# Will this change to a Trainium2 kernel pass its check?

The kernel runs 3 model parts in a row (gemma270, modernb, openelm) on the 8 cores of one Trainium2 chip. It is written with Tile and Bass and kept as a source tree under src/, which a build step joins into one file. The check builds it, runs it in the instruction-level simulator with the race detector on, and compares the outputs with a reference. The source before the change passes.

## The change

~~~diff
--- a/src/common/consts.py
+++ b/src/common/consts.py
@@ -53,7 +53,7 @@
     return pieces
 def gain_columns(core, rows, first, last):
     n = last - first
-    ps = core.arena.bank(7, [n], BF16)
+    ps = core.arena.bank(6, [n], BF16)
     core.nc.tensor.transpose(ps[:, 0:n], rows[0:n], core.tile("ident")[0:n, 0:n])
     core.nc.vector.tensor_copy(core.tile("gains")[:, first:last], ps[:, 0:n])
 def affine(core, out, src, scale, shift):
--- a/src/common/core.py
+++ b/src/common/core.py
@@ -1,4 +1,5 @@
 from src.common.acttable import ActTable
+from src.common.warm import Warm
 class Core:
     def __init__(self, tc, ins, outs, arena, scratch):
         self.tc, self.nc, self.ins, self.outs, self.arena, self.scratch = tc, tc.nc, ins, outs, arena, scratch
@@ -7,6 +8,7 @@
         self.gathered = {}
         self.columns = {}
         self.act = ActTable(self)
+        self.warm = Warm(self)
     def tile(self, name):
         return self.arena.tile(name)
     def tmp(self, tag, shape, dtype, bufs=2):
--- a/src/common/norms.py
+++ b/src/common/norms.py
@@ -20,13 +20,14 @@
     sq = core.tmp(tag, [P, *shape], BF16)
     core.nc.scalar.activation(sq[:], src, ACT.Square)
     return sq
-def rms(core, sums, x, shape, n, eps):
-    column_sums(core, sums, squares(core, x, shape), shape[0])
+def rms(core, sums, x, shape, n, eps, gap=0):
+    last = column_sums(core, sums, squares(core, x, shape), shape[0])
+    core.warm.fill(last, gap)
     return rstd(core, sums, n, eps)
 def rms_scale(core, out, x, gains, sums, n, eps):
     shape = x.shape[1:]
     z = core.tmp("work_a", [P, *shape], F32)
     core.nc.vector.tensor_tensor(z[:], x[:], gains, ALU.mult)
-    r = rms(core, sums, x[:], shape, n, eps)
+    r = rms(core, sums, x[:], shape, n, eps, 800)
     core.nc.vector.tensor_tensor(out[:], z[:], r[:].unsqueeze(1).to_broadcast([P, *shape]), ALU.mult)
 
--- /dev/null
+++ b/src/common/warm.py
@@ -0,0 +1,18 @@
+from src.common.hw import BANK_F32
+from src.common.order import after
+BANK = 7
+COLUMN_NS = 0.5
+class Warm:
+    def __init__(self, core):
+        self.core = core
+        self.out = None
+    def fill(self, last, ns):
+        core = self.core
+        zeros = core.tile("zeros")
+        if self.out is None:
+            self.out = core.arena.bank(BANK, [BANK_F32])
+            core.nc.vector.memset(zeros[:], 0.0)
+        for _ in range(round(ns / COLUMN_NS / BANK_F32)):
+            mm = core.nc.tensor.matmul(self.out[:, 0:BANK_F32], core.tile("ident")[:], zeros[:], start=True, stop=True)
+            after(core, mm, last)
+
--- a/src/gemma270/config.py
+++ b/src/gemma270/config.py
@@ -15,12 +15,12 @@
         self.key_tiles = size // 16
         self.hidden_step = hidden_step
         self.score_banks, self.turn_banks, self.mix_bank = banks["scores"], banks["turn"], banks["mix"]
-        self.out_bank, self.sum_bank = banks["out"], banks["sums"]
-A = Group("A", 0, 64, 4, scores=(4, 5), turn=(0, 7), mix=6, out=3, sums=3)
-B = Group("B", 64, 96, 2, scores=(4, 5, 6, 7), turn=(0, 1), mix=2, out=2, sums=1)
+        self.out_bank, self.sum_bank, self.query_banks = banks["out"], banks["sums"], banks["queries"]
+A = Group("A", 0, 64, 4, scores=(4, 5), turn=(0, 1), mix=6, out=3, sums=3, queries=(6,))
+B = Group("B", 64, 96, 2, scores=(4, 5, 6), turn=(0, 1), mix=2, out=2, sums=1, queries=(6, 2))
 GROUPS = (A, B)
 HIDDEN_BANKS = (0, 1)
-KEY_BANK, VALUE_BANK, QUERY_BANKS = 4, 5, (6, 7)
+KEY_BANK, VALUE_BANK = 4, 5
 G_A, G_QN, G_KN, G_A2, G_M, G_M2 = 0, 10, 14, 18, 28, 38
 def gain_row(ins, name, first, count):
     return ins[f"gemma270_{name}"].rearrange("l (k p) -> (l k) p", p=128), first, count, 1
--- a/src/gemma270/ffn.py
+++ b/src/gemma270/ffn.py
@@ -8,7 +8,7 @@
         self.acc, self.sums = output_bank(core, g)
         self.last = self.product = None
     def add(self):
-        add_normed(self.core, self.g, self.acc, self.sums, G_M2 + 5 * self.i, self.core.tile(f"g{self.i}.eps2{self.g.tag}"))
+        add_normed(self.core, self.g, self.acc, self.sums, self.last, G_M2 + 5 * self.i, self.core.tile(f"g{self.i}.eps2{self.g.tag}"))
     def down(self, f):
         core, s, n = self.core, f"g{self.i}.", self.g.size
         hid, w = core.tile(s + "hid" + self.g.tag), core.stream[f"{s}w_down{f // 4}"]
--- a/src/gemma270/plan.py
+++ b/src/gemma270/plan.py
@@ -2,7 +2,7 @@
 from src.common.hw import BF16, F32, I32
 from src.common.stream import rows_of
 from src.gemma270.config import A, DIM_TILES, GROUPS, HIDDEN_TILES, LAYERS, TOKENS
-STAGES = ["g0.preA", "g0.preB", "g0.attA", "g0.attB", "g0.outA", "g0.outB", "g0.ffnA", "g0.postA", "g1.preA", "g0.ffnB"]
+STAGES = ["g0.preA", "g0.preB", "g0.attA", "g0.outA", "g0.ffnA", "g0.attB", "g0.outB", "g0.postA", "g1.preA", "g0.ffnB"]
 STAGES += ["g1.attA", "g1.preB", "g1.outA", "g1.ffnA", "g1.attB", "g1.postA", "g1.outB", "g1.ffnB", "g1.postB"]
 def buffers():
     n = TOKENS
@@ -24,7 +24,7 @@
         for g in GROUPS:
             s, t, m = f"g{i}.", g.tag, g.size
             early = "load" if i == 0 else "g0.ffnA"
-            end = "ffn" + t
+            end = "attB" if g is A else "ffnB"
             b += [
                 Buf(s + "h" + t, [DIM_TILES, m], BF16, s + "pre" + t, s + "pre" + ("B" if i == 0 else t)),
                 Buf(s + "k" + t, [2, m], BF16, s + "pre" + t, s + "att" + t),
--- a/src/gemma270/project.py
+++ b/src/gemma270/project.py
@@ -8,11 +8,13 @@
     bank = core.arena.bank(g.out_bank, [DIM_TILES * n])
     own = g.sum_bank == g.out_bank
     return view(bank, DIM_TILES, n), bank[:, DIM_TILES * n : (DIM_TILES + 1) * n] if own else None
-def add_normed(core, g, ps, sums, first_gain, plus=None):
+def add_normed(core, g, ps, sums, last, first_gain, plus=None):
     n, x, v = g.size, core.tile("g.x" + g.tag), core.nc.vector
     shape = [P, DIM_TILES, n]
     sums = core.arena.bank(g.sum_bank, [n])[:, 0:n] if sums is None else sums
-    norms.column_sums(core, sums, norms.squares(core, ps, [DIM_TILES, n]), DIM_TILES)
+    core.warm.fill(last, 500)
+    done = norms.column_sums(core, sums, norms.squares(core, ps, [DIM_TILES, n]), DIM_TILES)
+    core.warm.fill(done, 1500)
     z = core.tmp("work_a", shape, F32)
     v.tensor_tensor(z[:], ps, core.gain_block(first_gain, DIM_TILES, n), ALU.mult)
     r = norms.rstd(core, sums, DIM, EPS, plus=plus)
@@ -23,8 +25,8 @@
     m, w = core.tile(s + "mix" + g.tag), core.stream[s + "w_o"]
     ps, sums = output_bank(core, g)
     for o in range(DIM_TILES):
-        chain(core, ps[:, o, :], [(w[:, 2 * a + e, cols(o)], m[:, e, a, :]) for a in range(4) for e in range(2)])
-    add_normed(core, g, ps, sums, G_A2 + 5 * i)
+        last = chain(core, ps[:, o, :], [(w[:, 2 * a + e, cols(o)], m[:, e, a, :]) for a in range(4) for e in range(2)])
+    add_normed(core, g, ps, sums, last, G_A2 + 5 * i)
     x, h, r, plus = (core.tile(t + g.tag) for t in ("g.x", s + "h2", s + "r2", s + "eps2"))
     core.nc.vector.tensor_tensor(h[:], x[:], core.gain_block(G_M + 5 * i, DIM_TILES, n), ALU.mult)
     sums = core.arena.bank(g.sum_bank, [n])[:, 0:n]
--- a/src/gemma270/qkv.py
+++ b/src/gemma270/qkv.py
@@ -4,7 +4,7 @@
 from src.common.hw import ACT
 from src.common.matmul import chain, cols, project
 from src.common.order import as_written
-from src.gemma270.config import DIM, DIM_TILES, EPS, G_A, G_KN, G_QN, GROUPS, HEAD, KEY_BANK, QUERY_BANKS, VALUE_BANK
+from src.gemma270.config import DIM, DIM_TILES, EPS, G_A, G_KN, G_QN, GROUPS, HEAD, KEY_BANK, VALUE_BANK
 def tables(core, i, kinds="kq"):
     s = f"g{i}."
     cos, sin = core.tile("g.cos"), core.tile("g.sin")
@@ -39,7 +39,7 @@
     heads = 512 // (2 * n)
     c, sn = (core.tile(f"{s}q{x}")[:, :, g.cols] for x in "cs")
     for j, first in enumerate(range(0, 4, heads)):
-        ps = core.arena.bank(QUERY_BANKS[j], [heads * 2 * n])[:, 0 : heads * 2 * n].rearrange("p (h e n) -> p h e n", h=heads, e=2)
+        ps = core.arena.bank(g.query_banks[j], [heads * 2 * n])[:, 0 : heads * 2 * n].rearrange("p (h e n) -> p h e n", h=heads, e=2)
         for a in range(heads):
             for e in range(2):
                 done = project(core, ps[:, a, e, :], core.stream[s + "w_q"], cols(2 * (first + a) + e), h, DIM_TILES)
--- a/src/modernb/attend.py
+++ b/src/modernb/attend.py
@@ -5,20 +5,20 @@
 from src.modernb.config import KEY_TILES, PAIRS
 def scores(core, a):
     q, keys = core.tile("m.q"), core.tile("m.keys")
-    ps = core.arena.bank(a % 4, [512])
+    ps = core.arena.bank(a % 3, [512])
     pick = keys[:, :, a, :].rearrange("p r (j i) -> p j r i", i=16)
     core.nc.tensor.matmul(ps[:, 0:512], q[:, a].rearrange("p s n -> p (s n)"), pick, start=True, stop=False)
     core.nc.tensor.matmul(ps[:, 0:512], core.tile("ident")[:], core.tile("m.mask")[:], start=False, stop=True)
     return ps[:, 0:512]
 def mix(core, a, p):
     nc, vals, out = core.nc, core.tile("m.vals"), core.tile("m.mix")
-    ps = view(core.arena.bank(4 + a % 2, [512], BF16), KEY_TILES, P)
+    ps = view(core.arena.bank(3 + a % 2, [512], BF16), KEY_TILES, P)
     for j in range(KEY_TILES):
         nc.tensor.transpose(ps[:, j, :], p[:, cols(j)], core.tile("ident")[:])
     pt = core.tmp("turned", [P, KEY_TILES, P], BF16)
     copy = nc.vector.tensor_copy if a % 2 else nc.scalar.copy
     copy(pt[:], ps)
-    ps = core.arena.bank(6 + a % 2, [P])
+    ps = core.arena.bank(5 + a % 2, [P])
     chain(core, ps[:, 0:P], [(vals[:, j, cols(a)], pt[:, j, :]) for j in range(KEY_TILES)])
     for half, copy in enumerate((nc.vector.tensor_copy, nc.scalar.copy)):
         rows = slice(64 * half, 64 * half + 64)
--- a/src/modernb/output.py
+++ b/src/modernb/output.py
@@ -4,7 +4,7 @@
 from src.modernb.config import DIM_TILES, TOKENS
 def send(core):
     nc, y, rows = core.nc, core.tile("m.y"), core.tile("m.y_rows")
-    ps = view(core.arena.bank(7, [768], BF16), DIM_TILES, 128)
+    ps = view(core.arena.bank(6, [768], BF16), DIM_TILES, 128)
     for k in range(DIM_TILES):
         nc.tensor.transpose(ps[0:TOKENS, k, :], y[:, k, :], core.tile("ident")[:])
     nc.vector.tensor_copy(rows[:], ps[0:TOKENS].rearrange("p k f -> p (k f)"))
--- a/src/modernb/qkv.py
+++ b/src/modernb/qkv.py
@@ -33,7 +33,7 @@
     nc.gpsimd.memset(q[:], 0.0)
     with as_written(core, "PE"):
         take(core)
-        layer_norm(core, h, core.tile("m.x"), core.tile("m.x"), G_A, (6, 7))
+        layer_norm(core, h, core.tile("m.x"), core.tile("m.x"), G_A, (6, 5))
         a, b, _ = turned(core, 0, w["m.w_k"], h, 1.0)
         nc.vector.tensor_tensor(k[:], a[:], b[:], ALU.add)
         flat = lambda t: t.rearrange("p r k n -> p r (k n)")
--- a/src/openelm/attend.py
+++ b/src/openelm/attend.py
@@ -22,7 +22,7 @@
     pt, pt_new = core.tile("o.pt"), core.tile("o.pt_new")
     own = core.tmp("o_own", [P, SEQS], BF16)
     nc.vector.tensor_scalar(own[0:ROWS], core.tile("owner")[0:ROWS, 0:SEQS], p[:, PAST : PAST + 1], None, ALU.mult)
-    ts = view(core.arena.bank(7, [SLOTS * ROWS]), SLOTS, ROWS)
+    ts = view(core.arena.bank(0, [SLOTS * ROWS]), SLOTS, ROWS)
     for j in range(SLOTS):
         nc.tensor.matmul(ts[0:KEY_PARTS, j, :], p[:, j * KEY_PARTS : (j + 1) * KEY_PARTS], ident, start=True, stop=True)
     nc.vector.tensor_copy(pt[:], ts[0:KEY_PARTS])
--- a/src/openelm/cache.py
+++ b/src/openelm/cache.py
@@ -6,7 +6,7 @@
     return 64 * len(PAIRS[n])
 def key_columns(core, n):
     nc, past, keys = core.nc, core.stream["o.k_past"], core.tile("o.keys")
-    ps = view(core.arena.bank(4 + n % 4, [1024], BF16), SLOTS, KEY_PARTS)
+    ps = view(core.arena.bank(4 + n % 3, [1024], BF16), SLOTS, KEY_PARTS)
     for half, (c, k) in enumerate(PAIRS[n]):
         for j in range(SLOTS):
             out = ps[64 * half : 64 * half + 64, j, :]
--- a/src/openelm/ffn.py
+++ b/src/openelm/ffn.py
@@ -10,7 +10,7 @@
     ex = Exchange(core, [parts], 1)
     first = 0
     for f, m in enumerate(HIDDEN):
-        ps = view(core.arena.bank(4 + f, [2 * ALL_SEQS]), 2, ALL_SEQS)
+        ps = view(core.arena.bank((4, 5, 6, 0)[f], [2 * ALL_SEQS]), 2, ALL_SEQS)
         for j, name in enumerate(("o.w_gate", "o.w_up")):
             chain(core, ps[0:m, j, :], [(w[name][:, k, first : first + m], h[:, k]) for k in range(DIM_TILES)])
         g = core.tmp("act", [P, ALL_SEQS], BF16)
--- a/src/schedule.py
+++ b/src/schedule.py
@@ -18,6 +18,7 @@
         Buf("gains", [88], F32, "load", "end"),
         Buf("ident", [128], BF16, "load", "end"),
         Buf("ones", [128], BF16, "load", "end"),
+        Buf("zeros", [512], BF16, "load", "end"),
         Buf("head_ones", [128], BF16, "load", "end"),
         Buf("turn", [128], BF16, "late", "end"),
         Buf("owner", [4], BF16, "late", "end"),
@@ -80,10 +81,13 @@
     second_layer(core, first)
 def first_layer(core):
     g_attend.attend(core, 0, A)
-    g_attend.attend(core, 0, B)
     g_project.project_out(core, 0, A)
+    ffn = Ffn(core, 0, A).run(0, 8)
+    with behind(core, ffn.last):
+        g_attend.attend(core, 0, B)
+    ffn.run(8, 16)
     g_project.project_out(core, 0, B)
-    Ffn(core, 0, A).run(0, 16).add()
+    ffn.add()
     core.ex = g_qkv.exchange(core, 1)
     g_qkv.tables(core, 1)
     g_qkv.keys_values(core, 1, A, core.ex)
~~~

## Review

The diff moves banks, reorders the stages of layer 0 and adds filler matmuls. What order do first_layer and second_layer issue after line 80, and what runs outside gemma?

~~~text
$ cat -n src/schedule.py | sed -n '80,159p'
80	    second_layer(core, first)
81	def first_layer(core):
82	    g_attend.attend(core, 0, A)
83	    g_attend.attend(core, 0, B)
84	    g_project.project_out(core, 0, A)
85	    g_project.project_out(core, 0, B)
86	    Ffn(core, 0, A).run(0, 16).add()
87	    core.ex = g_qkv.exchange(core, 1)
88	    g_qkv.tables(core, 1)
89	    g_qkv.keys_values(core, 1, A, core.ex)
90	    g_qkv.queries(core, 1, A)
91	    return Ffn(core, 0, B).run(0, 16)
92	def second_layer(core, before):
93	    before.add()
94	    with behind(core, before.last):
95	        g_attend.attend(core, 1, A)
96	    g_qkv.keys_values(core, 1, B, core.ex)
97	    core.ex.close()
98	    g_project.project_out(core, 1, A)
99	    g_qkv.queries(core, 1, B)
100	    ffn = Ffn(core, 1, A).run(0, 16)
101	    with behind(core, ffn.last):
102	        g_attend.attend(core, 1, B)
103	    ffn.add()
104	    g_output.finish(core, A)
105	    g_project.project_out(core, 1, B)
106	    ffn = Ffn(core, 1, B).run(0, 16)
107	    with behind(core, ffn.product):
108	        g_output.send(core, A, (4, 5))
109	    ffn.add()
110	    g_output.finish(core, B)
111	    g_output.store(core, A)
112	def run(tc, stack, ins, outs):
113	    arena = Arena(tc, stack, buffers(), STAGES)
114	    scratch = stack.enter_context(tc.sbuf_pool(name="scratch", bufs=2))
115	    core = core_module.Core(tc, ins, outs, arena, scratch)
116	    core.stream = Stream(core)
117	    begin(core)
118	    gemma(core)
119	    weights = o_plan.weights(core.ins)
120	    last = m_qkv.qkv(core)
121	    with behind(core, *last):
122	        for n in range(5):
123	            o_cache.key_columns(core, n)
124	    core.stream.hold(core.tile("m.keys"), core.tile("m.vals"))
125	    core.stream.run([*o_plan.cache(core)[1:], *weights])
126	    m_attend.attend(core)
127	    g_output.send(core, B, (0, 1))
128	    m_project.project_out(core)
129	    m_ffn.ffn(core)
130	    o_cache.value_rows(core)
131	    o_qkv.take(core)
132	    o_qkv.qkv(core)
133	    m_output.send(core)
134	    core.nc.gpsimd.memset(core.tile("o.q")[:], 0.0)
135	    o_qkv.place(core)
136	    o_attend.attend(core)
137	    o_project.project_out(core)
138	    g_output.store(core, B)
139	    m_output.store(core)
140	    o_ffn.ffn(core)
141	    o_output.finish(core)
~~~

Where is each buffer placed, and how do the stage names given to Buf decide who shares bytes?

~~~text
$ cat -n src/common/arena.py | sed -n '1,80p'
1	from src.common.hw import BANK_BYTES, BANK_F32, BF16, F32, P, width
2	SBUF_BYTES = 207 * 1024
3	SCRATCH_BYTES = 29 * 1024
4	class Buf:
5	    def __init__(self, name, shape, dtype, first, last, parts=P):
6	        self.name, self.shape, self.dtype, self.first, self.last, self.parts = name, list(shape), dtype, first, last, parts
7	        size = width(dtype)
8	        for n in shape:
9	            size *= n
10	        self.bytes = -(-size // 32) * 32
11	        self.offset = None
12	def lay_out(bufs, stages):
13	    order = {s: i for i, s in enumerate(stages)}
14	    top, done = 0, []
15	    for b in sorted(bufs, key=lambda b: -b.bytes):
16	        lo, hi = order[b.first], order[b.last]
17	        assert lo <= hi, b.name
18	        near = sorted((d for d in done if order[d.first] <= hi and order[d.last] >= lo), key=lambda d: d.offset)
19	        at = 0
20	        for d in near:
21	            if at + b.bytes <= d.offset:
22	                break
23	            at = max(at, d.offset + d.bytes)
24	        b.offset = at
25	        done.append(b)
26	        top = max(top, at + b.bytes)
27	    return top
28	class Arena:
29	    def __init__(self, tc, stack, bufs, stages):
30	        self.bufs = {b.name: b for b in bufs}
31	        assert len(self.bufs) == len(bufs)
32	        self.fixed = lay_out(bufs, stages)
33	        self.ring_bytes = (SBUF_BYTES - SCRATCH_BYTES - self.fixed) // 64 * 64
34	        print("bytes: fixed", self.fixed, "ring", self.ring_bytes)
35	        assert self.ring_bytes > 0
36	        self.sbuf = stack.enter_context(tc.sbuf_pool(name="arena", bufs=1))
37	        self.psum = stack.enter_context(tc.psum_pool(name="banks", bufs=1))
38	        self.at = 0
39	        self.count = 0
40	        self.tiles = {}
41	    def tile(self, name):
42	        if name not in self.tiles:
43	            b = self.bufs[name]
44	            self.tiles[name] = self.sbuf.tile([b.parts, *b.shape], b.dtype, name=f"a_{b.name}", tag=f"a_{b.name}", offset=b.offset)
45	        return self.tiles[name]
46	    def chunk(self, name, shape, dtype=BF16, parts=P):
47	        size = width(dtype)
48	        for n in shape:
49	            size *= n
50	        size = -(-size // 64) * 64
51	        if self.at + size > self.ring_bytes:
52	            self.at = 0
53	        at, self.at = self.at, self.at + size
54	        return self.sbuf.tile([parts, *shape], dtype, name=f"w_{name}", tag=f"w_{name}", offset=self.fixed + at)
55	    def bank(self, first, shape, dtype=F32, parts=P):
56	        size = width(dtype)
57	        for n in shape:
58	            size *= n
59	        banks = -(-size // BANK_BYTES)
60	        assert first + banks <= 8
61	        self.count += 1
62	        whole = self.psum.tile([P, banks * BANK_F32 * 4 // width(dtype)], dtype, name=f"b{first}_{self.count}", tag=f"b{first}_{self.count}", offset=first * BANK_BYTES)
63	        return whole
64	def view(tile, *dims, parts=P, start=0):
65	    n = 1
66	    for d in dims:
67	        n *= d
68	    flat = tile[0:parts, start : start + n]
69	    if len(dims) == 1:
70	        return flat
71	    names = "abcd"[: len(dims)]
72	    return flat.rearrange(f"p ({' '.join(names)}) -> p {' '.join(names)}", **dict(zip(names, dims)))
~~~

Tiles are placed at fixed offsets by stage spans, and line 62 opens a fresh tile per call at a fixed bank offset, so a Warm tile kept in bank 7 would clash with a bank 7 user issued while it is still in use. Which calls of bank( exist over src?

~~~text
$ grep -rnE 'bank\(|BANK|[Bb]anks|_bank' src
src/modernb/norm.py:4:def layer_norm(core, out, x, xb, first_gain, banks):
src/modernb/norm.py:8:    sums = core.arena.bank(banks[0], [TOKENS])[:, 0:TOKENS]
src/modernb/norm.py:12:    sums = core.arena.bank(banks[1], [TOKENS])[:, 0:TOKENS]
src/modernb/output.py:7:    ps = view(core.arena.bank(7, [768], BF16), DIM_TILES, 128)
src/modernb/project.py:8:    ps = view(core.arena.bank(0, [384]), DIM_TILES, TOKENS)
src/modernb/ffn.py:9:        ps = view(core.arena.bank(3 + f % 4, [2 * TOKENS]), 2, TOKENS)
src/modernb/ffn.py:15:    ps = view(core.arena.bank(0, [384]), DIM_TILES, TOKENS)
src/modernb/attend.py:8:    ps = core.arena.bank(a % 4, [512])
src/modernb/attend.py:15:    ps = view(core.arena.bank(4 + a % 2, [512], BF16), KEY_TILES, P)
src/modernb/attend.py:21:    ps = core.arena.bank(6 + a % 2, [P])
src/modernb/load.py:11:    ps = view(core.arena.bank(3, [2 * TOKENS], BF16), 2, TOKENS)
src/modernb/qkv.py:16:    ps = view(core.arena.bank(bank, [384]), DIM_TILES, TOKENS)
src/modernb/qkv.py:24:    ps2 = view(core.arena.bank(bank + 1, [384]), DIM_TILES, TOKENS)
src/modernb/qkv.py:41:        ps = core.arena.bank(2, [1024])
src/common/arena.py:1:from src.common.hw import BANK_BYTES, BANK_F32, BF16, F32, P, width
src/common/arena.py:37:        self.psum = stack.enter_context(tc.psum_pool(name="banks", bufs=1))
src/common/arena.py:55:    def bank(self, first, shape, dtype=F32, parts=P):
src/common/arena.py:59:        banks = -(-size // BANK_BYTES)
src/common/arena.py:60:        assert first + banks <= 8
src/common/arena.py:62:        whole = self.psum.tile([P, banks * BANK_F32 * 4 // width(dtype)], dtype, name=f"b{first}_{self.count}", tag=f"b{first}_{self.count}", offset=first * BANK_BYTES)
src/common/consts.py:56:    ps = core.arena.bank(7, [n], BF16)
src/common/hw.py:7:BANK_BYTES = 2048
src/common/hw.py:8:BANK_F32 = 512
src/gemma270/config.py:10:    def __init__(self, tag, first, size, hidden_step, **banks):
src/gemma270/config.py:17:        self.score_banks, self.turn_banks, self.mix_bank = banks["scores"], banks["turn"], banks["mix"]
src/gemma270/config.py:18:        self.out_bank, self.sum_bank = banks["out"], banks["sums"]
src/gemma270/config.py:22:HIDDEN_BANKS = (0, 1)
src/gemma270/config.py:23:KEY_BANK, VALUE_BANK, QUERY_BANKS = 4, 5, (6, 7)
src/gemma270/output.py:7:def send(core, g, banks):
src/gemma270/output.py:12:        ps = view(core.arena.bank(banks[s], [640], BF16), DIM_TILES, 128)
src/gemma270/project.py:6:def output_bank(core, g):
src/gemma270/project.py:8:    bank = core.arena.bank(g.out_bank, [DIM_TILES * n])
src/gemma270/project.py:9:    own = g.sum_bank == g.out_bank
src/gemma270/project.py:14:    sums = core.arena.bank(g.sum_bank, [n])[:, 0:n] if sums is None else sums
src/gemma270/project.py:24:    ps, sums = output_bank(core, g)
src/gemma270/project.py:30:    sums = core.arena.bank(g.sum_bank, [n])[:, 0:n]
src/gemma270/ffn.py:3:from src.gemma270.config import DIM_TILES, G_M2, HIDDEN_BANKS, HIDDEN_TILES
src/gemma270/ffn.py:4:from src.gemma270.project import add_normed, output_bank
src/gemma270/ffn.py:8:        self.acc, self.sums = output_bank(core, g)
src/gemma270/ffn.py:22:            ps = core.arena.bank(HIDDEN_BANKS[t // step % 2], [step * 2 * n])[:, 0 : step * 2 * n].rearrange("p (f j n) -> p f j n", f=step, j=2)
(72 lines in all)
~~~

Which buffers of the gemma plan end at attB, outB or ffnA, and who is live where once the stages move?

~~~text
$ cat -n src/gemma270/plan.py | sed -n '1,80p'
1	from src.common.arena import Buf
2	from src.common.hw import BF16, F32, I32
3	from src.common.stream import rows_of
4	from src.gemma270.config import A, DIM_TILES, GROUPS, HIDDEN_TILES, LAYERS, TOKENS
5	STAGES = ["g0.preA", "g0.preB", "g0.attA", "g0.attB", "g0.outA", "g0.outB", "g0.ffnA", "g0.postA", "g1.preA", "g0.ffnB"]
6	STAGES += ["g1.attA", "g1.preB", "g1.outA", "g1.ffnA", "g1.attB", "g1.postA", "g1.outB", "g1.ffnB", "g1.postB"]
7	def buffers():
8	    n = TOKENS
9	    b = [
10	        Buf("g.x_rows", [2, 640], BF16, "load", "load", parts=80),
11	        Buf("g.turn_rows", [2, 2, 128], BF16, "load", "load", parts=80),
12	        Buf("g.cos", [n], F32, "load", "g1.preA"),
13	        Buf("g.sin", [n], F32, "load", "g1.preA"),
14	        Buf("g.key_pos", [256], I32, "load", "g0.preB"),
15	        Buf("g.mask", [256], BF16, "g0.preB", "g1.attB"),
16	        Buf("g.y", [DIM_TILES, n], BF16, "g1.postA", "m.out"),
17	    ]
18	    for g in GROUPS:
19	        b.append(Buf("g.x" + g.tag, [DIM_TILES, g.size], F32, "load", "g1.post" + g.tag))
20	        b.append(Buf("g.y_rows" + g.tag, [2, 640], BF16, "g1.postA", "m.out", parts=g.size // 2))
21	    for i in range(LAYERS):
22	        for kind in ("qc", "qs", "kc", "ks"):
23	            b.append(Buf(f"g{i}.{kind}", [2, n], F32, f"g{i}.preA" if i == 0 else "g0.ffnA", f"g{i}.preB"))
24	        for g in GROUPS:
25	            s, t, m = f"g{i}.", g.tag, g.size
26	            early = "load" if i == 0 else "g0.ffnA"
27	            end = "ffn" + t
28	            b += [
29	                Buf(s + "h" + t, [DIM_TILES, m], BF16, s + "pre" + t, s + "pre" + ("B" if i == 0 else t)),
30	                Buf(s + "k" + t, [2, m], BF16, s + "pre" + t, s + "att" + t),
31	                Buf(s + "v" + t, [256], BF16, s + "pre" + t, s + "att" + t, parts=m),
32	                Buf(s + "q" + t, [2, g.blocks, 4, 32], BF16, s + "pre" + t, s + "att" + t),
33	                Buf(s + "qsq" + t, [2, g.blocks, 4, 32], BF16, s + "pre" + t, s + "att" + t),
34	                Buf(s + "rq" + t, [g.blocks], F32, s + "att" + t, s + "att" + t),
35	                Buf(s + "keys" + t, [8, 2, m], BF16, early, s + "attB"),
36	                Buf(s + "vals" + t, [g.key_tiles, 256], BF16, early, s + "attB"),
37	                Buf(s + "mix" + t, [2, 4, m], BF16, s + "att" + t, s + "out" + t),
38	                Buf(s + "h2" + t, [DIM_TILES, m], BF16, s + "out" + t, s + end),
39	                Buf(s + "r2" + t, [m], F32, s + "out" + t, s + end),
40	                Buf(s + "eps2" + t, [m], F32, s + "out" + t, f"g{i}.postA" if g is A else "g1.postB" if i else "g1.preB"),
41	                Buf(s + "hid" + t, [HIDDEN_TILES, m], BF16, s + "ffn" + t, s + end),
42	            ]
43	    return b
44	def weights(ins, i):
45	    w = lambda name: ins[f"gemma270_{name}"][i]
46	    s = f"g{i}."
47	    loads = [
48	        (s + "w_k", rows_of(w("w_k"), 5), [5, 256]),
49	        (s + "w_v", rows_of(w("w_v"), 5), [5, 256]),
50	        (s + "w_q", rows_of(w("w_q"), 5), [5, 1024]),
51	        (s + "w_o", rows_of(w("w_o"), 8), [8, 640]),
52	    ]
53	    for c in range(4):
54	        cols = slice(512 * c, 512 * c + 512)
55	        loads.append((f"{s}w_gate{c}", rows_of(w("w_gate")[:, cols], 5), [5, 512]))
56	        loads.append((f"{s}w_up{c}", rows_of(w("w_up")[:, cols], 5), [5, 512]))
57	        loads.append((f"{s}w_down{c}", rows_of(w("w_down")[cols, :], 4), [4, 640]))
58	    return loads
~~~

The listing of 72 lines stopped inside src/gemma270; plan.py lines 23 to 41 give the spans that the reorder moves, with h2A, r2A and hidA now ending at attB. Which remaining bank requests in gemma270 use which bank?

~~~text
$ grep -rnE '\.bank\(|_banks?\b|_BANKS?\b|banks\[' src/gemma270
src/gemma270/config.py:17:        self.score_banks, self.turn_banks, self.mix_bank = banks["scores"], banks["turn"], banks["mix"]
src/gemma270/config.py:18:        self.out_bank, self.sum_bank = banks["out"], banks["sums"]
src/gemma270/config.py:22:HIDDEN_BANKS = (0, 1)
src/gemma270/config.py:23:KEY_BANK, VALUE_BANK, QUERY_BANKS = 4, 5, (6, 7)
src/gemma270/output.py:12:        ps = view(core.arena.bank(banks[s], [640], BF16), DIM_TILES, 128)
src/gemma270/project.py:6:def output_bank(core, g):
src/gemma270/project.py:8:    bank = core.arena.bank(g.out_bank, [DIM_TILES * n])
src/gemma270/project.py:9:    own = g.sum_bank == g.out_bank
src/gemma270/project.py:14:    sums = core.arena.bank(g.sum_bank, [n])[:, 0:n] if sums is None else sums
src/gemma270/project.py:24:    ps, sums = output_bank(core, g)
src/gemma270/project.py:30:    sums = core.arena.bank(g.sum_bank, [n])[:, 0:n]
src/gemma270/ffn.py:3:from src.gemma270.config import DIM_TILES, G_M2, HIDDEN_BANKS, HIDDEN_TILES
src/gemma270/ffn.py:4:from src.gemma270.project import add_normed, output_bank
src/gemma270/ffn.py:8:        self.acc, self.sums = output_bank(core, g)
src/gemma270/ffn.py:22:            ps = core.arena.bank(HIDDEN_BANKS[t // step % 2], [step * 2 * n])[:, 0 : step * 2 * n].rearrange("p (f j n) -> p f j n", f=step, j=2)
src/gemma270/attend.py:21:        ps = core.arena.bank(g.score_banks[core.scores % len(g.score_banks)], [size])
src/gemma270/attend.py:35:        ps = view(core.arena.bank(g.turn_banks[core.turns % 2], [512], BF16), 4, P)
src/gemma270/attend.py:41:    ps = view(core.arena.bank(g.mix_bank, [256]), 2, P)
src/gemma270/load.py:14:        got = view(core.arena.bank(half, [480], BF16), 2 * len(tiles), 80)
src/gemma270/load.py:25:        got = view(core.arena.bank(2 + j, [160], BF16), 2, 80)
src/gemma270/qkv.py:7:from src.gemma270.config import DIM, DIM_TILES, EPS, G_A, G_KN, G_QN, GROUPS, HEAD, KEY_BANK, QUERY_BANKS, VALUE_BANK
src/gemma270/qkv.py:22:        norms.rms_scale(core, h, x, core.gain_block(G_A + 5 * i, DIM_TILES, n), core.arena.bank(g.sum_bank, [n])[:, 0:n], DIM, EPS)
src/gemma270/qkv.py:23:        ps = view(core.arena.bank(KEY_BANK, [2 * n]), 2, n)
src/gemma270/qkv.py:26:        ps_v = core.arena.bank(VALUE_BANK, [256])
src/gemma270/qkv.py:28:        sums = core.arena.bank(g.sum_bank, [n])[:, 0:n]
src/gemma270/qkv.py:42:        ps = core.arena.bank(QUERY_BANKS[j], [heads * 2 * n])[:, 0 : heads * 2 * n].rearrange("p (h e n) -> p h e n", h=heads, e=2)
src/gemma270/qkv.py:55:    sums = core.arena.bank(g.sum_bank, [g.blocks])
~~~

Which openelm lines place PSUM tiles and in which banks?

~~~text
$ grep -rnE '\.bank\(|bank|norm.*\(|sums' src/openelm
src/openelm/output.py:9:    total = core.arena.bank(0, [288])
src/openelm/output.py:17:        ps = view(core.arena.bank(1 + half, [768], BF16), 6, 128)
src/openelm/project.py:15:    ps = view(core.arena.bank(1, [36]), DIM_TILES, SEQS)
src/openelm/project.py:23:    r = norms.rms(core, core.arena.bank(2, [SEQS])[:, 0:SEQS], x2, [DIM_TILES, SEQS], DIM, EPS)
src/openelm/ffn.py:13:        ps = view(core.arena.bank(4 + f, [2 * ALL_SEQS]), 2, ALL_SEQS)
src/openelm/ffn.py:20:    ps = view(core.arena.bank(3, [DIM_TILES * ALL_SEQS]), DIM_TILES, ALL_SEQS)
src/openelm/cache.py:9:    ps = view(core.arena.bank(4 + n % 4, [1024], BF16), SLOTS, KEY_PARTS)
src/openelm/attend.py:14:    ps = core.arena.bank(5, [1024])
src/openelm/attend.py:20:    softmax.normalize(core, [p[:]], inv)
src/openelm/attend.py:25:    ts = view(core.arena.bank(7, [SLOTS * ROWS]), SLOTS, ROWS)
src/openelm/attend.py:29:    new = core.arena.bank(4, [ROWS])
src/openelm/attend.py:35:    ps = view(core.arena.bank(3, [COUPLES * 8]), COUPLES, 8)
src/openelm/qkv.py:11:    r = norms.rms(core, core.arena.bank(0, [SEQS])[:, 0:SEQS], x[:], [HALF_TILES, SEQS], 768, EPS)
src/openelm/qkv.py:22:    ps = view(core.arena.bank(1, [24]), 8, SEQS)
src/openelm/qkv.py:28:    vs = core.arena.bank(2, [192])
src/openelm/qkv.py:37:    sq = norms.squares(core, raw[:], [24], tag="sq")
src/openelm/qkv.py:38:    sums = core.arena.bank(3, [24])
src/openelm/qkv.py:39:    nc.tensor.matmul(sums[:, 0:24], core.tile("head_ones")[:], sq[:], start=True, stop=True)
src/openelm/qkv.py:40:    r = norms.rstd(core, sums[:, 0:24], HEAD, EPS, tag="rstd")
src/openelm/qkv.py:44:    turned = core.arena.bank(4, [24])
~~~

In the listings and the diff, each bank 7 number seen outside Warm is one that the diff moves; attend.py indexes score_banks by a running counter. With B's score banks cut to three, how many score tiles does one attention block hold at once?

~~~text
$ cat -n src/gemma270/attend.py | sed -n '1,75p'
1	from src.common import softmax
2	from src.common.arena import view
3	from src.common.hw import BF16, P
4	from src.common.matmul import chain
5	from src.gemma270.config import A, B
6	from src.gemma270.qkv import row_scales
7	BANK_KEYS = 512
8	def key_tile(j):
9	    return (A, j) if j < A.key_tiles else (B, j - A.key_tiles)
10	def scores(core, i, g, b):
11	    s = f"g{i}."
12	    q = core.tile(s + "q" + g.tag)[:, :, b - g.first_block]
13	    n = 256 * (b + 1)
14	    out = []
15	    for first in range(0, n, BANK_KEYS):
16	        size = min(BANK_KEYS, n - first)
17	        masked = first + size == n
18	        owner, j = key_tile(first // P)
19	        keys = core.tile(s + "keys" + owner.tag)
20	        pick = lambda e: keys[:, :, e, 16 * j : 16 * j + size // 8].rearrange("p r (j i) -> p j r i", i=16)
21	        ps = core.arena.bank(g.score_banks[core.scores % len(g.score_banks)], [size])
22	        core.scores += 1
23	        for e in range(2):
24	            core.nc.tensor.matmul(ps[:, 0:size], q[:, e].rearrange("p h q -> p (h q)"), pick(e), start=e == 0, stop=e == 1 and not masked)
25	        if masked:
26	            core.nc.tensor.matmul(ps[:, size - 256 : size], core.tile("ident")[:], core.tile("g.mask")[:], start=False, stop=True)
27	        out.append(ps[:, 0:size])
28	    return out
29	def mix(core, i, g, b, p):
30	    nc, s = core.nc, f"g{i}."
31	    tiles = 2 * (b + 1)
32	    pt = core.tmp("turned", [P, 10, P], BF16)
33	    for first in range(0, tiles, 4):
34	        size = min(4, tiles - first)
35	        ps = view(core.arena.bank(g.turn_banks[core.turns % 2], [512], BF16), 4, P)
36	        for j in range(size):
37	            nc.tensor.transpose(ps[:, j, :], p[:, (first + j) * P : (first + j + 1) * P], core.tile("ident")[:])
38	        copy = nc.vector.tensor_copy if core.turns % 2 else nc.scalar.copy
39	        copy(pt[:, first : first + size, :], ps[:, 0:size, :])
40	        core.turns += 1
41	    ps = view(core.arena.bank(g.mix_bank, [256]), 2, P)
42	    for e in range(2):
43	        pairs = []
44	        for j in range(tiles):
45	            owner, t = key_tile(j)
46	            pairs.append((core.tile(s + "vals" + owner.tag)[:, t, e * P : (e + 1) * P], pt[:, j, :]))
47	        chain(core, ps[:, e, :], pairs)
48	    first = 32 * (b - g.first_block)
49	    out = core.tile(s + "mix" + g.tag)[:, :, :, first : first + 32]
50	    copy = nc.vector.tensor_copy if b % 2 else nc.scalar.copy
51	    copy(out, ps.rearrange("p e (h q) -> p e h q", h=4))
52	def attend(core, i, g):
53	    row_scales(core, i, g)
54	    core.turns = core.scores = 0
55	    waiting = None
56	    rq = core.tile(f"g{i}.rq{g.tag}")
57	    for b in range(g.first_block, g.first_block + g.blocks):
58	        parts = scores(core, i, g, b)
59	        p = core.tmp("probs", [P, 1280], BF16)
60	        outs = [p[:, BANK_KEYS * c : BANK_KEYS * c + x.shape[1]] for c, x in enumerate(parts)]
61	        inv = softmax.exponentials(core, outs, parts, rq[:, b - g.first_block : b - g.first_block + 1])
62	        softmax.normalize(core, outs, inv)
63	        if waiting:
64	            mix(core, i, g, *waiting)
65	        waiting = (b, p)
66	    mix(core, i, g, *waiting)
~~~

Does Ffn.run keep any state in PSUM or SBUF between run(0, 8) and run(8, 16), across which attention B is now issued?

~~~text
$ cat -n src/gemma270/ffn.py | sed -n '1,50p'
1	from src.common.hw import ACT, ALU, BF16, F32, P
2	from src.common.matmul import cols, project
3	from src.gemma270.config import DIM_TILES, G_M2, HIDDEN_BANKS, HIDDEN_TILES
4	from src.gemma270.project import add_normed, output_bank
5	class Ffn:
6	    def __init__(self, core, i, g):
7	        self.core, self.i, self.g = core, i, g
8	        self.acc, self.sums = output_bank(core, g)
9	        self.last = self.product = None
10	    def add(self):
11	        add_normed(self.core, self.g, self.acc, self.sums, G_M2 + 5 * self.i, self.core.tile(f"g{self.i}.eps2{self.g.tag}"))
12	    def down(self, f):
13	        core, s, n = self.core, f"g{self.i}.", self.g.size
14	        hid, w = core.tile(s + "hid" + self.g.tag), core.stream[f"{s}w_down{f // 4}"]
15	        for o in range(DIM_TILES):
16	            start, stop = f == 0 and o == 0, f == HIDDEN_TILES - 1
17	            self.last = core.nc.tensor.matmul(self.acc[:, o, :], w[:, f % 4, cols(o)], hid[:, f, :], start=start, stop=stop, skip_group_check=True)
18	    def run(self, first, last):
19	        core, s, n, step = self.core, f"g{self.i}.", self.g.size, self.g.hidden_step
20	        h, hid, r = (core.tile(s + t + self.g.tag) for t in ("h2", "hid", "r2"))
21	        for t in range(first, last, step):
22	            ps = core.arena.bank(HIDDEN_BANKS[t // step % 2], [step * 2 * n])[:, 0 : step * 2 * n].rearrange("p (f j n) -> p f j n", f=step, j=2)
23	            for f in range(step):
24	                c, at = (t + f) // 4, cols((t + f) % 4)
25	                project(core, ps[:, f, 0, :], core.stream[f"{s}w_gate{c}"], at, h, DIM_TILES)
26	                project(core, ps[:, f, 1, :], core.stream[f"{s}w_up{c}"], at, h, DIM_TILES)
27	            a = core.tmp("act", [P, step, n], BF16)
28	            gate = core.tmp("gate", [P, step, n], F32)
29	            core.nc.vector.tensor_tensor(gate[:], ps[:, :, 0, :], r[:].unsqueeze(1).to_broadcast([P, step, n]), ALU.mult)
30	            core.act(a[:], gate[:], ACT.Gelu_apprx_tanh)
31	            self.product = core.nc.vector.tensor_tensor(hid[:, t : t + step, :], a[:], ps[:, :, 1, :], ALU.mult)
32	            for f in range(t - step, t):
33	                if f >= 0:
34	                    self.down(f)
35	        if last == HIDDEN_TILES:
36	            for f in range(HIDDEN_TILES - step, HIDDEN_TILES):
37	                self.down(f)
38	        return self
~~~

What do add_normed and project_out read and in which bank, and does a live accumulator share a bank with sums?

~~~text
$ cat -n src/gemma270/project.py | sed -n '1,45p'
1	from src.common import norms
2	from src.common.arena import view
3	from src.common.hw import ALU, F32, P
4	from src.common.matmul import chain, cols
5	from src.gemma270.config import DIM, DIM_TILES, EPS, G_A2, G_M
6	def output_bank(core, g):
7	    n = g.size
8	    bank = core.arena.bank(g.out_bank, [DIM_TILES * n])
9	    own = g.sum_bank == g.out_bank
10	    return view(bank, DIM_TILES, n), bank[:, DIM_TILES * n : (DIM_TILES + 1) * n] if own else None
11	def add_normed(core, g, ps, sums, first_gain, plus=None):
12	    n, x, v = g.size, core.tile("g.x" + g.tag), core.nc.vector
13	    shape = [P, DIM_TILES, n]
14	    sums = core.arena.bank(g.sum_bank, [n])[:, 0:n] if sums is None else sums
15	    norms.column_sums(core, sums, norms.squares(core, ps, [DIM_TILES, n]), DIM_TILES)
16	    z = core.tmp("work_a", shape, F32)
17	    v.tensor_tensor(z[:], ps, core.gain_block(first_gain, DIM_TILES, n), ALU.mult)
18	    r = norms.rstd(core, sums, DIM, EPS, plus=plus)
19	    v.tensor_tensor(z[:], z[:], r[:].unsqueeze(1).to_broadcast(shape), ALU.mult)
20	    v.tensor_tensor(x[:], x[:], z[:], ALU.add)
21	def project_out(core, i, g):
22	    s, n = f"g{i}.", g.size
23	    m, w = core.tile(s + "mix" + g.tag), core.stream[s + "w_o"]
24	    ps, sums = output_bank(core, g)
25	    for o in range(DIM_TILES):
26	        chain(core, ps[:, o, :], [(w[:, 2 * a + e, cols(o)], m[:, e, a, :]) for a in range(4) for e in range(2)])
27	    add_normed(core, g, ps, sums, G_A2 + 5 * i)
28	    x, h, r, plus = (core.tile(t + g.tag) for t in ("g.x", s + "h2", s + "r2", s + "eps2"))
29	    core.nc.vector.tensor_tensor(h[:], x[:], core.gain_block(G_M + 5 * i, DIM_TILES, n), ALU.mult)
30	    sums = core.arena.bank(g.sum_bank, [n])[:, 0:n]
31	    norms.column_sums(core, sums, norms.squares(core, x[:], [DIM_TILES, n]), DIM_TILES)
32	    norms.rstd(core, sums, DIM, EPS, out=r)
33	    core.nc.vector.tensor_scalar(plus[:], sums, DIM * EPS, (DIM * EPS) ** 2, ALU.mult, ALU.add)
~~~

Does column_sums return the last matmul, as the diff's last and done assume?

~~~text
$ cat -n src/common/norms.py | sed -n '1,35p'
1	from src.common.hw import ACT, ALU, BF16, F32, P
2	def column_sums(core, out, src, tiles, ones=None):
3	    ones = core.tile("ones") if ones is None else ones
4	    for k in range(tiles):
5	        done = core.nc.tensor.matmul(out, ones[:], src[:, k, :], start=k == 0, stop=k == tiles - 1)
6	    return done
7	def rstd(core, sums, n, eps, tag="rstd", bufs=2, out=None, plus=None):
8	    parts, size = sums.shape
9	    log = core.tmp("rstd_ln", [P, size], F32, bufs)
10	    if out is None:
11	        out = core.tmp(tag, [P, size], F32, bufs)
12	    if plus is None:
13	        core.act(log[0:parts], sums, ACT.Ln, bias=core.eps(n * eps)[0:parts])
14	    else:
15	        core.nc.vector.tensor_tensor(log[0:parts], sums, plus[:], ALU.add)
16	        core.act(log[0:parts], log[0:parts], ACT.Ln)
17	    core.act(out[0:parts], log[0:parts], ACT.Exp, scale=-0.5)
18	    return out
19	def squares(core, src, shape, tag="sq"):
20	    sq = core.tmp(tag, [P, *shape], BF16)
21	    core.nc.scalar.activation(sq[:], src, ACT.Square)
22	    return sq
23	def rms(core, sums, x, shape, n, eps):
24	    column_sums(core, sums, squares(core, x, shape), shape[0])
25	    return rstd(core, sums, n, eps)
26	def rms_scale(core, out, x, gains, sums, n, eps):
27	    shape = x.shape[1:]
28	    z = core.tmp("work_a", [P, *shape], F32)
29	    core.nc.vector.tensor_tensor(z[:], x[:], gains, ALU.mult)
30	    r = rms(core, sums, x[:], shape, n, eps)
31	    core.nc.vector.tensor_tensor(out[:], z[:], r[:].unsqueeze(1).to_broadcast([P, *shape]), ALU.mult)
~~~

How are after, behind and as_written defined, and what do they add to the schedule?

~~~text
$ grep -rnE . src/common/order.py
1:from contextlib import ExitStack, contextmanager
2:from concourse import mybir
3:def ins_of(x):
4:    return getattr(x, "ins", x)
5:def after(core, later, *earlier):
6:    info = mybir.DependencyInfo(mybir.DependencyClass.NoSync, mybir.DependencyReason.DATA)
7:    for e in earlier:
8:        core.tc.add_manual_dep(ins_of(later), ins_of(e).name, info, reason="order set by hand")
9:def as_written(core, *engines):
10:    names = {"PE": mybir.EngineType.PE, "DVE": mybir.EngineType.DVE, "ACT": mybir.EngineType.Activation, "Pool": mybir.EngineType.Pool, "SP": mybir.EngineType.SP}
11:    return core.tc.manual_schedule(engines={names[e] for e in engines})
12:@contextmanager
13:def behind(core, *earlier):
14:    with ExitStack() as stack:
15:        for e in earlier:
16:            stack.enter_context(core.tc.issue_after(ins_of(e)))
17:        yield
~~~

How does ActTable order the activation tables, when Exp of attention B now lies between two Gelu runs?

~~~text
$ cat -n src/common/acttable.py | sed -n '1,60p'
1	from src.common.order import after
2	SETS = {"Exp": "natural_log_exp_and_others", "Ln": "natural_log_exp_and_others", "Gelu_apprx_tanh": "gelu_apprx_tanh_and_others", "Silu": "silu_and_others"}
3	class ActTable:
4	    def __init__(self, core):
5	        self.core, self.set, self.load, self.used = core, None, None, []
6	    def want(self, name):
7	        if SETS[name] != self.set:
8	            self.set = SETS[name]
9	            self.load = self.core.nc.scalar.preload_act_table_set(self.set)
10	            if self.used:
11	                after(self.core, self.load, *self.used)
12	            self.used = []
13	    def __call__(self, out, in_, func, **kw):
14	        self.want(func.name)
15	        done = self.core.nc.scalar.activation(out, in_, func, **kw)
16	        after(self.core, done, self.load)
17	        self.used.append(done)
18	        return done
~~~

ActTable line 11 puts the table load for Gelu of run(8, 16) behind every Exp of attention B, while run(8, 16) and attention B both use banks 0 and 1. Banks 0 and 1 stay open. Does the changed kernel pass the check?

## Verdict

1. The change reserves bank 7 for filler matmuls, moves its former users, reorders layer 0, and puts attention B between the halves of Ffn A.
2. Spans: project.py writes h2A and r2A, which ffn.py reads, and ffn.py writes and reads hidA, until run(8, 16), issued before project_out B; plan.py's new end attB keeps them apart from mixB and rqB. eps2A lasts to g0.postA. The g1 keys start at g0.ffnA, now before the g0 keys end at g0.attB.
3. Banks: attend.py lines 13 to 21 need at most 1280 / 512, so three score banks. Accumulator A keeps bank 3, which attention B does not use. The diff moves the old bank 7 users seen.
4. Filler: zeros is set once before its first read, and after() adds a NoSync edge to an earlier matmul.
5. Heaviest risk, open: acttable.py line 11 puts the later Gelu behind the Exp calls already made through core.act. If run(8, 16) took bank 0 before attention B's turn tile, both would wait for ever. softmax.py was not read, and no line read proves program-order grants. The old project_out B and Ffn A shared bank 1 in a similar way, which closes nothing but weighs toward passing.

Forecast: passes.

## The check

~~~text
tile_stack_gemma270_modernb_openelm.py: 42 modules, 1426 lines
Relative error of output 0 in the simulator: 5.274e-03
Relative error of output 1 in the simulator: 6.055e-03
Relative error of output 2 in the simulator: 6.312e-03
1 passed
~~~

## What the pass rests on

The changed kernel passed, so no hazard fired, though that does not show why. This run restores plan.py line 27 alone, so h2A, r2A and hidA end at ffnA again. Does the kernel fail once group A's feed-forward bytes may be given to attention B?

The end stage attB in plan.py keeps h2A, r2A and hidA apart from mixB and rqB, which begin at g0.attB. With the old end, mixB or rqB may be placed on bytes that run(8, 16) still reads. A first write to them should wait for the last use in run(8, 16), while the Gelu there is held by acttable.py line 11 behind attention B's Exp calls. These need a probs or scale tile from attention B itself, so the scheduler should find a cycle and refuse the build as a deadlock.

~~~diff
--- a/src/gemma270/plan.py
+++ b/src/gemma270/plan.py
@@ -24,7 +24,7 @@
         for g in GROUPS:
             s, t, m = f"g{i}.", g.tag, g.size
             early = "load" if i == 0 else "g0.ffnA"
-            end = "attB" if g is A else "ffnB"
+            end = "ffn" + t
             b += [
                 Buf(s + "h" + t, [DIM_TILES, m], BF16, s + "pre" + t, s + "pre" + ("B" if i == 0 else t)),
                 Buf(s + "k" + t, [2, m], BF16, s + "pre" + t, s + "att" + t),
~~~

The build likely stops with a scheduler deadlock on tile slots, naming a g0 tile of attention B such as a_g0.mixB or a_g0.rqB against a_g0.hidA, a_g0.h2A or a_g0.r2A; the simulator never runs.

~~~text
tile_stack_gemma270_modernb_openelm.py: 42 modules, 1426 lines
E   concourse.bass_interp.DeadlockException: Deadlock detected!
E   Tile w_o.v_past_3270 (needed by I-4622, InstRemoteWaitInc from src/common/stream.py:16) is waiting for a slot of tag 'w_o.v_past' (without tag= or offset=, a tile's tag is its name) of pool 'arena' (bufs=1); live tiles on the bytes of that tag's free slots: w_g1.w_down0_473, w_g1.w_gate1_478.
E   Tile w_g1.w_down2_503 (needed by I-4562, InstRemoteWaitInc from src/common/stream.py:16) is waiting for a slot of tag 'w_g1.w_down2' (without tag= or offset=, a tile's tag is its name) of pool 'arena' (bufs=1); live tiles on the bytes of that tag's free slots: w_g0.w_o_159.
E   Tile b4_35_999 (needed by I-1000, InstMatmult from src/gemma270/attend.py:24) is waiting for a slot of tag 'b4_35' (without tag= or offset=, a tile's tag is its name) of pool 'banks' (bufs=1); live tiles on the bytes of that tag's free slots: b4_32_975.
E   Tile b5_39_1043 (needed by I-1044, InstMatmult from src/gemma270/attend.py:24) is waiting for a slot of tag 'b5_39' (without tag= or offset=, a tile's tag is its name) of pool 'banks' (bufs=1); live tiles on the bytes of that tag's free slots: b5_33_978.
E   Tile b6_40_1046 (needed by I-1047, InstMatmult from src/gemma270/attend.py:24) is waiting for a slot of tag 'b6_40' (without tag= or offset=, a tile's tag is its name) of pool 'banks' (bufs=1); live tiles on the bytes of that tag's free slots: b6_34_996.
E   Tile a_g0.rqB_970 (needed by I-974, InstActivation from src/common/acttable.py:15) is waiting for a slot of tag 'a_g0.rqB' (without tag= or offset=, a tile's tag is its name) of pool 'arena' (bufs=1); live tiles on the bytes of that tag's free slots: a_g0.hidA_849.
E   If tiles on the same bytes must be live at the same time, give one of them other bytes, for example with offset= or a larger ring window.
Core 0 deadlocked waiting for tile slot w_o.v_past_3270 (space=SB, bytes=1179648, tag=Some("w_o.v_past_arena_95")) in I-4622
Core 0 deadlocked waiting for tile slot w_g1.w_down2_503 (space=SB, bytes=655360, tag=Some("w_g1.w_down2_arena_95")) in I-4562
Core 0 deadlocked waiting for tile slot b4_35_999 (space=PSUM, bytes=262144, tag=Some("b4_35_banks_98")) in I-1000
Core 0 deadlocked waiting for tile slot b5_39_1043 (space=PSUM, bytes=262144, tag=Some("b5_39_banks_98")) in I-1044
Core 0 deadlocked waiting for tile slot b6_40_1046 (space=PSUM, bytes=262144, tag=Some("b6_40_banks_98")) in I-1047
Core 0 deadlocked waiting for tile slot a_g0.rqB_970 (space=SB, bytes=4096, tag=Some("a_g0.rqB_arena_95")) in I-974
(cores stuck: [0]; every core's waits and its program are in check.log)
1 failed
~~~

## Why

In src/gemma270/plan.py the changed line ends hidA of layer 0 at attB, so lay_out keeps it apart from rqB, whose span is g0.attB. Attention B is issued between run(0, 8) and run(8, 16), which still uses hidA. With the old end restored, the build stopped in a deadlock: rqB, needed by an activation from acttable.py line 15, waited for bytes that live hidA held. Acttable.py line 11 orders the table load for the later Gelu behind that activation, which closes a circle. The run bears out the shared bytes; it does not isolate line 11, nor test h2A, r2A, mixB or banks 0 and 1. In these runs the kernel held where hidA and rqB had separate bytes or uses that did not interleave, and failed where they shared bytes and attention B came between the halves of Ffn A.

Read before the verdict: src/schedule.py:80-159, src/common/arena.py:1-80, src/gemma270/plan.py:1-80, src/gemma270/attend.py:1-75, src/gemma270/ffn.py:1-50, src/gemma270/project.py:1-45, src/common/norms.py:1-35, src/common/acttable.py:1-60.
